# Will this change to a Trainium2 kernel pass its check?

The kernel runs 3 model parts in a row (eva02, sana, gemma270) on the 8 cores of one Trainium2 chip. It is written with Tile and Bass and kept as a source tree under src/, which a build step joins into one file. The check builds it, runs it in the instruction-level simulator with the race detector on, and compares the outputs with a reference. The source before the change passes.

## The change

~~~diff
--- a/src/common/arena.py
+++ b/src/common/arena.py
@@ -1,7 +1,7 @@
 from concourse import mybir
 F32, BF16 = mybir.dt.float32, mybir.dt.bfloat16
 SLOT, SLOTS = 7168, 14
-SIZES = {"consts": 5120, "rows": 5120, "cache": 34816, "land": 19200, "work": 48128, "ring": SLOTS * SLOT}
+SIZES = {"consts": 5696, "rows": 5120, "cache": 34816, "land": 19200, "work": 47552, "ring": SLOTS * SLOT}
 REGIONS, TOTAL = {}, 0
 for _name, _size in SIZES.items():
     REGIONS[_name] = (TOTAL, _size)
--- a/src/common/env.py
+++ b/src/common/env.py
@@ -10,13 +10,14 @@
         self.tc, self.arena, self.ins, self.nc = tc, arena, ins, tc.nc
         self.lanes, self.stream, self.consts = Lanes(tc), Stream(tc, arena), Consts(tc, arena)
         e, s, g = (lambda n: ins["eva02_" + n]), (lambda n: ins["sana_" + n]), (lambda n: ins["gemma270_" + n])
-        self.vec_a = Vectors(tc, arena, "vec_a", 1856, [("e_" + n, e(n)) for n in ("g_a", "b_a", "g_m", "b_m", "g_hid", "b_hid", "b_q", "b_k", "b_v")]
+        self.vec_n = Vectors(tc, arena, "vec_n", 3392, [("e_" + n, e(n)) for n in ("g_a", "b_a")])
+        self.vec_a = Vectors(tc, arena, "vec_a", 1856, [("e_" + n, e(n)) for n in ("g_m", "b_m", "g_hid", "b_hid", "b_q", "b_k", "b_v")]
                              + [("g_" + n, g(n)) for n in ("g_a", "g_a2", "g_m", "g_m2", "g_qn", "g_kn")] + [("g_" + n, g(n)[0, :]) for n in ("cos", "sin")])
         self.vec_b = Vectors(tc, arena, "vec_b", 2624, [("s_" + n, s(n)) for n in ("g_a", "b_a", "g_m", "b_m", "b_q", "b_mup")])
         self.rows = RowBias(tc, arena, "rows", "rows", 0, 2496, [
             ("e_b_down", 0, 0, e("b_down")), ("s_b_mdown", 0, 1344, s("b_mdown")), ("e_b_up", 32, 0, e("b_up")), ("s_b_v", 32, 1344, s("b_v")),
             ("e_b_o", 64, 0, e("b_o")), ("s_b_o", 64, 1344, s("b_o")), ("e_b_gate", 96, 0, e("b_gate")), ("s_b_k", 96, 1344, s("b_k"))])
-        self.sems, self.norms = {}, {n: scratch(arena, n, 3392 + 256 * i) for i, n in enumerate(NORMS)}
+        self.sems, self.norms = {}, {n: scratch(arena, n, 4160 + 256 * i) for i, n in enumerate(NORMS)}
     def sem(self, name):
         if name not in self.sems:
             self.sems[name] = self.tc.alloc_semaphore(name)
--- a/src/common/stream.py
+++ b/src/common/stream.py
@@ -8,9 +8,15 @@
         self.filled = [tc.alloc_semaphore(f"filled{i}") for i in range(SLOTS)]
         self.level = [0] * SLOTS
         self.slots = [arena.place(f"slot{i}", [128, SLOT // 2], BF16, "ring", i * SLOT) for i in range(SLOTS)]
+        self.fences = {}
         self.loads, self.issued, self.taken, self.credit, self.target = [], 0, 0, {}, {}
     def add(self, loads):
         self.loads += loads
+    def fence(self, name):
+        self.fences[name] = len(self.loads)
+    def lift(self, name, s, lane, count):
+        del self.fences[name]
+        self.pump(s, after=(lane, count))
     def slot(self, n):
         return self.slots[n % SLOTS]
     def view(self, n):
@@ -26,7 +32,7 @@
     def pump(self, s, upto=None, after=None):
         if after:
             self.nc.sync.wait_ge(after[0].sem, after[1])
-        while self.issued < min(upto or len(self.loads), len(self.loads)):
+        while self.issued < min([upto or len(self.loads), len(self.loads), *self.fences.values()]):
             n = self.issued
             if n >= SLOTS:
                 if n - SLOTS not in self.credit:
--- a/src/common/vectors.py
+++ b/src/common/vectors.py
@@ -11,8 +11,7 @@
         self.landed, self.total = tc.alloc_semaphore(name), 0
     def load(self, s, queue, clear):
         if clear:
-            n = s.dve.sig(self.nc.vector.memset(self.rows[:], 0.0))
-            queue.wait_ge(s.dve.sem, n)
+            queue.wait_ge(s.dve.sem, s.dve.sig(self.nc.vector.memset(self.rows[:], 0.0)))
         s.uses(self.rows)
         for key, vec in self.entries:
             at, full = self.col[key], vec.shape[0] // 128
@@ -24,7 +23,7 @@
                 self.total += 16
     def transpose(self, s, ident, ready, bank):
         s.pe.wait_dma(self.landed, self.total)
-        s.pe.wait(s.dve, ready)
+        s.pe.wait(s.dve, max(ready, s.dve.n))
         ps = self.arena.bank16(bank)[:, 0:self.n]
         n = s.pe.sig(self.nc.tensor.transpose(ps, self.rows[0:self.n, :], ident[0:self.n, 0:self.n]))
         s.dve.wait(s.pe, n)
--- a/src/eva02/attention.py
+++ b/src/eva02/attention.py
@@ -8,9 +8,10 @@
     warm = lambda bank, n: spin(env.nc, s, env.arena, bank, env.consts.ident, t["raw"][:, K, 0:512], n, [])
     for u in ((K, 0), (K, 1), (Q, 0)):
         pr.matmuls(u, range(4))
-    for u in ((K, 0), (K, 1), (Q, 0)):
-        pr.finish(u, range(4, 8))
+    pr.finish((K, 0), range(4, 8))
+    pr.finish((K, 1), range(4, 8))
     pr.turn((K, 0))
+    pr.finish((Q, 0), range(4, 8))
     pr.turn((K, 1))
     env.stream.pump(s, 14, after=(s.pe, pr.last))
     pr.matmuls((V, 0), range(4))
@@ -41,22 +42,17 @@
     mx.read[3] = [pr.read["val", 0]]
     s.pe.wait(*pr.turned[Q, 1])
     mx.prepare(0)
+    rows = mx.rows(0, 6)
     mix.open(0, mx.read[0] + mx.read[1])
     warm(7, 3)
-    rows = mx.rows(0, 6)
-    warm(7, 4)
     s.pe.wait(*pr.read["val", 1])
     def between(r):
         mx.unit(4 + r // 2, r % 2, 3)
-        if r < 2:
-            warm(4, 2)
     end = mix.chunk(0, 2, rows, between)
     mx.prepare(1)
-    s.pe.wait(*mix.s_read[0][0])
-    warm(0, 4)
+    rows = mx.rows(1, 6)
     mix.open(1, [])
-    rows = mx.rows(1, 6)
-    warm(7, 4)
+    warm(7, 3)
     mix.divide(0, 2, end, on_act=False)
     end = mix.chunk(1, 3, rows, between=lambda r: warm(7, 2) if r < 2 else None)
     for i in range(2):
--- a/src/eva02/hidden.py
+++ b/src/eva02/hidden.py
@@ -1,5 +1,6 @@
 from src.common.ops import ADD, FN, MULT, SUB
 from src.common.turn import Turner
+from src.common.warm import spin
 def scalars(env, s, t):
     nc, m = env.nc, (env.norms["e_h"], env.norms["e_p"])
     s.dve.sig(nc.vector.tensor_copy(t["stat_all"][:, 0], t["stat"][:]))
@@ -30,6 +31,7 @@
 def down_partner(env, s, t):
     nc, ar = env.nc, env.arena
     m, ready = scalars(env, s, t)
+    spin(nc, s, ar, 6, env.consts.ident, t["h2T"][:].rearrange("p a b -> p (a b)")[:, 0:512], 14, [])
     par = turned(env, s, t, 1, m[1], ready[1], [4, 5], [], (s.act, s.dve))
     par.pair(0)
     par.pair(1)
@@ -38,6 +40,8 @@
     for k in range(11):
         if k % 3 == 0:
             loads.append(env.stream.take(s))
+            if k == 0:
+                env.stream.lift("stats", s, s.pe, s.pe.n)
         if k % 2 == 0 and k // 2 + 2 < 6:
             par.pair(k // 2 + 2)
         elif k % 2:
@@ -52,7 +56,7 @@
     s.hold(s.act, s.act.sig(nc.scalar.copy(t["part_out"][:, 0:512], ar.bank(0))), t["part_out"], ar.pairs[0])
     s.dve.wait(s.pe, last[1])
     s.hold(s.dve, s.dve.sig(nc.vector.tensor_copy(t["part_out"][:, 512:1024], ar.bank(1))), t["part_out"], ar.pairs[0])
-    s.uses(t["hid"], t["hidT"], env.consts.half, env.vec_a.cols, *ar.pairs[2:])
+    s.uses(t["h2T"], t["hid"], t["hidT"], env.consts.half, env.vec_a.cols, *ar.pairs[2:])
     return loads
 def down_own(env, s, t, loads):
     last = {}
--- a/src/eva02/mlp_in.py
+++ b/src/eva02/mlp_in.py
@@ -28,9 +28,9 @@
     nc, ar, xh, v, pair = env.nc, env.arena, t["xh"], env.vec_a, env.arena.pairs[0]
     q = [norm.apply(xh[:, i * 256:i * 256 + 256], pair[:, i * 256:i * 256 + 256]) for i in range(4)]
     tiles = [(xh[:, k * 128:k * 128 + 128], q[k // 2], v("e_g_m", k), v("e_b_m", k), t["h2T"][:, k, :]) for k in range(8)]
-    got = Turner(nc, s, ar, env.consts.ident, tiles, [2, 3], lanes=(s.act, s.dve)).all()
-    for x in got[-1], got[-3]:
-        s.hold(*x, t["h2T"], ar.pairs[1])
+    got = Turner(nc, s, ar, env.consts.ident, tiles, [2, 3, 6, 7], lanes=(s.act, s.dve)).all()
+    for i, x in enumerate(got[1::2]):
+        s.hold(*x, t["h2T"], ar.pairs[(1, 1, 3, 3)[i]])
     s.act.wait(*q[3])
     a = s.act.sig(nc.scalar.copy(t["x2"][:], pair[:, :]))
     s.hold(s.act, a, pair, t["x2"])
--- a/src/eva02/own_norm.py
+++ b/src/eva02/own_norm.py
@@ -3,28 +3,30 @@
 from src.common.warm import spin
 def run(env, s, t, g):
     nc, c, x, xh = env.nc, env.consts, t["x_own"], t["xh"]
+    nc.scalar.preload_act_table_set("abs_reciprocal_sqrt_and_small")
     nc.sync.dma_start(out=x[:], in_=g("x")[:, :]).then_inc(env.sem("x_own"), 16)
+    env.vec_n.load(s, nc.scalar, False)
     c.load(nc.scalar)
-    env.vec_a.load(s, nc.scalar, True)
+    for i, n in enumerate(("cos", "sin")):
+        nc.scalar.dma_start(out=t["angles"][:, i], in_=g(n)[:, :].rearrange("(t p) c -> p t c", p=128)).then_inc(env.sem("angles"), 16)
     env.stream.pump(s, 1)
-    for i, n in enumerate(("cos", "sin")):
-        nc.sync.dma_start(out=t["angles"][:, i], in_=g(n)[:, :].rearrange("(t p) c -> p t c", p=128)).then_inc(env.sem("angles"), 16)
-    env.vec_b.load(s, nc.scalar, True)
-    env.rows.load(nc.scalar)
-    nc.scalar.preload_act_table_set("abs_reciprocal_sqrt_and_small")
+    env.vec_a.load(s, nc.sync, True)
+    env.vec_b.load(s, nc.sync, True)
+    env.rows.load(nc.sync)
     ready = c.make(s)
     norm = RowNorm(env, s, "e_a", 1e-6)
     s.dve.wait_dma(env.sem("x_own"), 16)
     norm.chunk(x[:, 0:512])
     norm.chunk(x[:, 512:1024])
     norm.finish()
-    v = env.vec_a
+    v = env.vec_n
     v.transpose(s, c.ident, ready, 7)
     s.act.wait(s.dve, v.ready)
     s.dve.wait(s.dve, v.ready)
+    before = [(s.dve, s.dve.n)]
     quarters = [norm.apply(xh[:, i * 256:i * 256 + 256], x[:, i * 256:i * 256 + 256]) for i in range(4)]
     tiles = [(xh[:, k * 128:k * 128 + 128], quarters[k // 2], v("e_g_a", k), v("e_b_a", k), (t["hT_a"], t["hT_b"])[k // 4][:, k % 4, :]) for k in range(8)]
-    got = Turner(nc, s, env.arena, c.ident, tiles, [0, 1, 2, 3], lanes=(s.act, s.dve)).all()
+    got = Turner(nc, s, env.arena, c.ident, tiles, [0, 1, 2, 3], before, lanes=(s.act, s.dve)).all()
     for k in (1, 3, 5, 7):
         s.hold(*got[k], (t["hT_a"], t["hT_b"])[k // 4])
     s.uses(x, xh, t["angles"], env.rows.tile, *(env.arena.pairs[i] for i in (0, 1, 3)))
@@ -35,7 +37,8 @@
     for i in range(2):
         for h in range(2):
             n = s.pool.sig(nc.gpsimd.tensor_copy(ex[:, i, :, h], t["angles"][:, i].unsqueeze(3).to_broadcast([128, 8, 32, 2])))
-    spin(nc, s, ar, 6, c.ident, c.half[:].rearrange("p a b -> p (a b)"), 8, [])
+    spin(nc, s, ar, 6, c.ident, c.half[:].rearrange("p a b -> p (a b)"), 10, [])
+    env.vec_a.transpose(s, c.ident, 0, 7)
     env.vec_b.transpose(s, c.ident, 0, 7)
     s.pe.wait(s.pool, n)
     for i in range(2):
@@ -45,6 +48,6 @@
         s.act.wait(s.pe, p)
         a = s.act.sig(nc.scalar.copy(t["trig"][:, i], ar.bank16(4 + i)))
     nc.scalar.preload_act_table_set("natural_log_exp_and_others")
-    spin(nc, s, ar, 6, c.ident, t["expand"][:, 0, 0:512], 24, [])
+    spin(nc, s, ar, 6, c.ident, t["expand"][:, 0, 0:512], 30, [])
     s.uses(t["expand"], t["angles"], t["trig"], c.half, ar.pairs[2], ar.pairs[3])
 
--- a/src/eva02/plan.py
+++ b/src/eva02/plan.py
@@ -9,7 +9,7 @@
     "probs": ([128, 6, 2, 512], BF16, "work", 23552),
     "recip": ([128, 512], F32, "work", 35840),
     "x_own": ([128, 1024], BF16, "work", 39936),
-    "xh": ([128, 1024], BF16, "work", 41984),
+    "xh": ([128, 1024], BF16, "work", 37888),
     "hT_a": ([128, 4, 128], BF16, "work", 44032),
     "hT_b": ([128, 4, 128], BF16, "work", 45056),
     "x2": ([128, 1024], F32, "work", 0),
--- a/src/gemma270/mlp.py
+++ b/src/gemma270/mlp.py
@@ -1,4 +1,4 @@
-from src.common.ops import ADD, FN, MULT, X
+from src.common.ops import ADD, FN, MULT
 from src.gemma270.project import bc
 from src.gemma270.rms import rstd, scale
 def norm(env, s, t):
@@ -45,11 +45,16 @@
     return s.dve.sig(nc.vector.tensor_copy(t["part"][:], ar.bank(5)[:, 0:80]))
 def final(env, s, t):
     nc, ar, v, y = env.nc, env.arena, env.vec_a, t["y_sum"]
-    n = s.dve.sig(nc.vector.tensor_reduce(out=y[:].rearrange("p k c -> p (k c)"), in_=t["parts"][:].rearrange("p r f -> p f r"), axis=X, op=ADD))
-    s.dve.wait(s.dve, n)
-    n = s.dve.sig(nc.vector.tensor_tensor(out=t["sq"][:], in0=y[:].rearrange("p k c -> p (k c)"), in1=y[:].rearrange("p k c -> p (k c)"), op=MULT))
+    for r in range(8):
+        x = nc.tensor.matmul(ar.bank(7)[:, 0:80], env.consts.ident, t["parts"][:, r, :], start=r == 0, stop=r == 7)
+    p = s.pe.sig(x)
+    s.dve.wait(s.pe, p)
+    s.act.wait(s.pe, p)
+    s.dve.sig(nc.vector.tensor_copy(y[:].rearrange("p k c -> p (k c)"), ar.bank(7)[:, 0:80]))
+    s.act.wait(s.dve, s.dve.n)
+    n = s.act.sig(nc.scalar.activation(out=t["sq"][:], in_=ar.bank(7)[:, 0:80], func=FN.Square))
     sq = t["sq"][:].rearrange("p (k c) -> p k c", k=5)
-    r = rstd(env, s, [sq[:, k] for k in range(5)], 6, t["r_m"][:], 640, (s.dve, n))
+    r = rstd(env, s, [sq[:, k] for k in range(5)], 6, t["r_m"][:], 640, (s.act, n))
     g = v.cols[:, v.col["g_g_m2"]:v.col["g_g_m2"] + 5].unsqueeze(2)
     tmp = t["h_n"][:].rearrange("p (k c) -> p k c", k=5)
     n = scale(env, s, y[:], y[:], bc(t["r_m"][:].unsqueeze(1), [128, 5, 16]), bc(g, [128, 5, 16]), tmp, r)
--- a/src/gemma270/plan.py
+++ b/src/gemma270/plan.py
@@ -8,12 +8,12 @@
     ("p_T", [128, 2, 18, 4], BF16), ("sums", [128, 8], F32), ("mix_g", [128, 4, 2, 2], BF16), ("r_o", [128, 2], F32),
     ("y_n", [128, 10], F32), ("x2_g", [128, 5, 2], F32), ("r_m", [128, 16], F32),
     ("h_n", [128, 80], F32), ("h2_g", [128, 5, 16], BF16), ("ge", [128, 2, 16], F32), ("hid_g", [128, 2, 16], BF16),
-    ("part", [128, 80], F32), ("y_sum", [128, 5, 16], F32), ("out_T", [128, 5, 16], BF16),
+    ("part", [128, 80], BF16), ("y_sum", [128, 5, 16], F32), ("out_T", [128, 5, 16], BF16),
     ("out_g", [128, 640], BF16),
 ]
 def plan():
     out = {"KT": ([128, 2, 2, 2176], BF16, "cache", 17408), "V": ([128, 2, 17, 256], BF16, "cache", 0),
-           "x_in": ([128, 8, 10], BF16, "land", 15712), "x2_all": ([128, 8, 10], F32, "land", 15872), "parts": ([128, 8, 80], F32, "land", 16192)}
+           "x_in": ([128, 8, 10], BF16, "land", 15712), "x2_all": ([128, 8, 10], F32, "land", 15872), "parts": ([128, 8, 80], BF16, "land", 16192)}
     at = 39808
     for name, shape, dt in SMALL:
         size = 4 if dt == F32 else 2
--- a/src/gemma270/project.py
+++ b/src/gemma270/project.py
@@ -16,16 +16,16 @@
     nc, ar, h = env.nc, env.arena, t["h"]
     (a, wa), (b, wb), (c, wkv) = (env.stream.take(s) for _ in range(3))
     s.pe.wait(s.dve, ready)
-    for k in range(5):
-        v = nc.tensor.matmul(ar.bank(2)[0:2, 0:256], h[:, k, :], wkv[:, 1, k, :], start=k == 0, stop=k == 4)
-    p_v = s.pe.sig(v)
     for m in range(10):
         for k in range(5):
             w = (wa[:, k] if k < 3 else wb[:, k - 3])[:, m * 128:m * 128 + 128] if m < 8 else wkv[:, 0, k, m % 2 * 128:m % 2 * 128 + 128]
             v = nc.tensor.matmul(ar.bank(1)[:, 2 * m:2 * m + 2], w, h[:, k, :], start=k == 0, stop=k == 4)
     p = s.pe.sig(v)
+    for k in range(5):
+        v = nc.tensor.matmul(ar.bank(2)[0:2, 0:256], h[:, k, :], wkv[:, 1, k, :], start=k == 0, stop=k == 4)
+    p_v = s.pe.sig(v)
     for n in (a, b, c):
-        env.stream.give(s, n, p)
+        env.stream.give(s, n, p_v)
     s.act.wait(s.pe, p)
     q = s.act.sig(nc.scalar.activation(out=t["sq_qk"][:], in_=ar.bank(1)[:, 0:20], func=FN.Square))
     s.act.wait(s.pe, p_v)
--- a/src/sana/attend.py
+++ b/src/sana/attend.py
@@ -31,7 +31,7 @@
         cols = slice(n * 384, n * 384 + 384)
         env.rows.open(c.ones, ar.bank(5 + n)[:, 0:384], "s_b_o", cols)
         nc.tensor.matmul(ar.bank(5 + n)[:, 0:384], c.ident, t["y"][:, cols], start=False, stop=False)
-    spin(nc, s, ar, 4, c.ident, t["hT_s"][:].rearrange("p a b -> p (a b)")[:, 0:512], 4, [])
+    spin(nc, s, ar, 4, c.ident, t["hT_s"][:].rearrange("p a b -> p (a b)")[:, 0:512], 6, [])
 def gather_states(env, s, t):
     nc, ar, bd = env.nc, env.arena, t["bd"]
     ps = ar.bank(3)[:, 0:297].rearrange("p (j f) -> p j f", f=33)
--- a/src/sana/enter.py
+++ b/src/sana/enter.py
@@ -16,9 +16,10 @@
     s.act.wait(s.dve, a)
     c = s.act.sig(nc.scalar.copy(x[:, 1024:1152], x[:, 0:128]))
     s.hold(s.act, c, x)
+    before = [(s.act, s.act.n), (s.dve, s.dve.n)]
     q = [norm.apply(xh[:, i * 256:i * 256 + 256], x[:, i * 256:i * 256 + 256]) for i in range(4)]
     tiles = [(xh[:, k % 8 * 128:k % 8 * 128 + 128], q[k % 8 // 2], v("s_g_a", k), v("s_b_a", k), t["hT_s"][:, k, :]) for k in range(9)]
-    return Turner(nc, s, ar, env.consts.ident, tiles, [6, 7, 3], [(s.act, s.act.n), (s.dve, s.dve.n)], lanes=(s.act, s.dve)).all()
+    return Turner(nc, s, ar, env.consts.ident, tiles, [6, 7, 3], before, lanes=(s.act, s.dve)).all()
 def keys_values(env, s, t, h):
     nc, ar, c = env.nc, env.arena, env.consts
     for w in h[0:1] + h[5:6]:
--- a/src/sana/layer.py
+++ b/src/sana/layer.py
@@ -2,16 +2,19 @@
 from src.eva02 import hidden
 from src.gemma270 import cache, hand
 from src.sana import attend, enter, mlp
+def attend_pe(s):
+    return s.pe.n
 def attention(env, s, t):
     q = attend.query(env, s, t)
     attend.open_residual(env, s, t)
-    cache.turn_keys(env, s, t, 2, [4])
+    cache.turn_keys(env, s, t, 2, [3, 4], lanes=(s.act, s.dve))
+    bd = attend.gather_states(env, s, t)
+    env.stream.lift("states", s, s.pe, attend_pe(s))
     hand.prepare(env, s, t)
-    bd = attend.gather_states(env, s, t)
     mx = attend.mix(env, s, t, q, bd)
     norm = mlp.out_projection(env, s, t, mx)
-    cache.turn_keys(env, s, t, 3, [0, 1, 2], [(s.dve, s.dve.n)])
-    h2, x3 = mlp.second_norm(env, s, t, norm)
+    free = cache.turn_keys(env, s, t, 3, [0, 1, 2])
+    h2, x3 = mlp.second_norm(env, s, t, norm, free)
     for x in h2[-1], h2[-2]:
         s.hold(*x, t["h2T_s"])
     s.hold(*x3, t["x3"])
@@ -41,6 +44,7 @@
             src = env.arena.bank((6, 7, 0)[n])[:, 0:384]
             v = lane.sig(nc.scalar.copy(t["part_s"][:, cols], src) if lane is s.act else nc.vector.tensor_copy(t["part_s"][:, cols], src))
             s.hold(lane, v, t["part_s"], env.arena.pairs[3], env.arena.pairs[0])
+        nc.scalar.preload_act_table_set("abs_reciprocal_sqrt_and_small")
         s.hold(*own[11], env.arena.pairs[1], env.arena.pairs[0])
         s.hold(*par[11], env.arena.pairs[1], env.arena.pairs[2], t["hidT_s"])
         s.uses(t["h2T_s"], t["h2T_s_par"], env.vec_b.cols)
--- a/src/sana/mlp.py
+++ b/src/sana/mlp.py
@@ -15,13 +15,13 @@
     for n, _ in loads:
         env.stream.give(s, n, p)
     norm.finish()
+    spin(nc, s, ar, 0, env.consts.ident, t["mixT"][:].rearrange("p a b -> p (a b)")[:, 0:512], 4, [])
     return norm
-def second_norm(env, s, t, norm):
+def second_norm(env, s, t, norm, free):
     nc, ar, xh, v = env.nc, env.arena, t["xh_s"], env.vec_b
-    spin(nc, s, ar, 3, env.consts.ident, t["mixT"][:].rearrange("p a b -> p (a b)")[:, 0:512], 6, [(s.act, s.act.n), (s.dve, s.dve.n - 4)])
     q = [norm.apply(xh[:, n * 384:n * 384 + 384], ar.bank(5 + n)[:, 0:384]) for n in range(3)]
     tiles = [(xh[:, k * 128:k * 128 + 128], q[k // 3], v("s_g_m", k), v("s_b_m", k), t["h2T_s"][:, k, :]) for k in range(9)]
-    got = Turner(nc, s, ar, env.consts.ident, tiles, [3, 4], lanes=(s.act, s.dve)).all()
+    got = Turner(nc, s, ar, env.consts.ident, tiles, [3, 4, 0, 1, 2], free, lanes=(s.act, s.dve)).all()
     s.act.wait(*q[2])
     for n in range(3):
         a = s.act.sig(nc.scalar.copy(t["x3"][:, n * 384:n * 384 + 384], ar.bank(5 + n)[:, 0:384]))
--- a/src/schedule.py
+++ b/src/schedule.py
@@ -16,10 +16,13 @@
     st.add(gemma_loads.keys(g, 0))
     st.add(eva[10:])
     st.add(gemma_loads.keys(g, 1))
-    st.add(sana[:9])
+    st.add(sana[:5])
+    st.fence("stats")
+    st.add(sana[5:9])
     st.add(gemma_loads.keys(g, 2))
     st.add(sana[9:12])
     st.add(gemma_loads.keys(g, 3))
+    st.fence("states")
     st.add(sana[12:])
     st.add(gemma_loads.weights(g))
 def run(env, outs):
@@ -34,7 +37,7 @@
         y0.store(ex)
         sana_layer.mlp_sections(env, t, ex)
         y1.send(ex)
+        y1.store(ex)
         gemma_layer.attention_section(env, t, ex)
-        y1.store(ex)
         gemma_layer.mlp_sections(env, t, ex, outs[2])
 
~~~

## Review

The diff calls cache.turn_keys with a lanes argument and takes a returned value named free in src/sana/layer.py, while the diff leaves the definition of turn_keys untouched. Where is turn_keys defined, what are its parameters, and which lines call it and gather_states?

~~~text
$ grep -rnE 'turn_keys|gather_states|\.lift\(|\.fence\(|hand\.prepare|def prepare|second_norm|out_projection' src
src/sana/layer.py:8:    cache.turn_keys(env, s, t, 2, [4])
src/sana/layer.py:9:    hand.prepare(env, s, t)
src/sana/layer.py:10:    bd = attend.gather_states(env, s, t)
src/sana/layer.py:12:    norm = mlp.out_projection(env, s, t, mx)
src/sana/layer.py:13:    cache.turn_keys(env, s, t, 3, [0, 1, 2], [(s.dve, s.dve.n)])
src/sana/layer.py:14:    h2, x3 = mlp.second_norm(env, s, t, norm)
src/sana/mlp.py:5:def out_projection(env, s, t, mx):
src/sana/mlp.py:19:def second_norm(env, s, t, norm):
src/sana/enter.py:68:    cache.turn_keys(env, s, t, 1, [4, 5], lanes=(s.act,))
src/sana/attend.py:35:def gather_states(env, s, t):
src/gemma270/hand.py:11:def prepare(env, s, t):
src/gemma270/layer.py:13:        leave.residual(env, s, t, leave.out_projection(env, s, t, n))
src/gemma270/leave.py:4:def out_projection(env, s, t, ready):
src/gemma270/cache.py:8:def turn_keys(env, s, t, i, banks, free=(), lanes=None):
src/eva02/layer.py:24:        cache.turn_keys(env, s, t, 0, [2, 3], lanes=(s.act, s.dve))
src/eva02/scores.py:18:    def prepare(self, ch):
src/eva02/mlp_in.py:12:def out_projection(env, s, t):
src/eva02/mlp_in.py:27:def second_norm(env, s, t, norm):
src/eva02/mlp_in.py:40:    second_norm(env, s, t, out_projection(env, s, t))
~~~

The grep put turn_keys at src/gemma270/cache.py:8 with parameters i, banks, free=() and lanes=None, and its four callers in src/eva02/layer.py, src/sana/enter.py and src/sana/layer.py. It did not show the body. What does turn_keys return, which PSUM banks and lanes does it use, and does it wait for the last readers of those banks?

~~~text
$ cat -n src/gemma270/cache.py | sed -n '1,60p'
1	from src.gemma270.loads import KEY_TILES
2	def load_values(env, s, t, lane, n):
3	    nc = env.nc
4	    nc.sync.wait_ge(lane.sem, n)
5	    for b in range(2):
6	        nc.sync.dma_start(out=t["V"][:, b], in_=env.ins["gemma270_v_past"][b, 0].rearrange("(p t) e -> p t e", p=128)).then_inc(env.sem("values"), 16)
7	    s.uses(t["V"])
8	def turn_keys(env, s, t, i, banks, free=(), lanes=None):
9	    nc, ar = env.nc, env.arena
10	    b, t0, t1 = KEY_TILES[i]
11	    load, w = env.stream.take(s)
12	    lanes, read, n = lanes or (s.act,), {}, 0
13	    for j in range(2):
14	        for a in range(t0, t1, 4):
15	            z, bank, lane = min(a + 4, t1), banks[n % len(banks)], lanes[n % len(lanes)]
16	            for x in read.get(bank, free):
17	                s.pe.wait(*x)
18	            for k in range(a, z):
19	                v = nc.tensor.transpose(ar.bank16(bank)[:, (k - a) * 128:(k - a) * 128 + 128], w[:, k - t0, j * 128:j * 128 + 128], env.consts.ident)
20	            p = s.pe.sig(v)
21	            lane.wait(s.pe, p)
22	            dst, src = t["KT"][:, b, j, a * 128:z * 128], ar.bank16(bank)[:, 0:(z - a) * 128]
23	            read[bank] = [(lane, lane.sig(nc.scalar.copy(dst, src) if lane is s.act else nc.vector.tensor_copy(dst, src)))]
24	            n += 1
25	    env.stream.give(s, load, p)
26	    s.uses(t["KT"])
27	    return [x for r in read.values() for x in r]
~~~

The file shows that turn_keys returns the last copy of each bank (line 27), that first use of a bank waits on free alone (line 16), and that an empty free gives no wait. The new call in src/sana/layer.py uses banks 3 and 4 with lanes act and dve, drops its return value, then calls gather_states, whose diff context names bank 3. What waits do src/sana/attend.py's gather_states, mix and open_residual hold on banks 3, 4 and 0 to 2?

~~~text
$ cat -n src/sana/attend.py | sed -n '1,75p'
1	from src.common.ops import ADD, FN, MAX, MULT
2	from src.common.turn import Turner
3	from src.common.warm import spin
4	def query(env, s, t):
5	    nc, ar, v = env.nc, env.arena, env.vec_b
6	    loads = [env.stream.take(s) for _ in range(3)]
7	    got = []
8	    for m in range(9):
9	        ps = ar.bank(m // 4)[:, m % 4 * 128:m % 4 * 128 + 128]
10	        for k in range(9):
11	            w = nc.tensor.matmul(ps, loads[k // 3][1][:, k % 3, m * 128:m * 128 + 128], t["hT_s"][:, k, :], start=k == 0, stop=k == 8)
12	        if m % 4 < 3 and m < 8:
13	            continue
14	        p = s.pe.sig(w)
15	        lane = (s.act, s.dve)[m // 4 % 2]
16	        lane.wait(s.pe, p)
17	        for i in range(m // 4 * 4, m + 1):
18	            src = ar.bank(m // 4)[:, i % 4 * 128:i % 4 * 128 + 128]
19	            if lane is s.act:
20	                x = nc.scalar.activation(out=t["qT"][:, i, :], in_=src, func=FN.Relu, bias=v("s_b_q", i), scale=1.0)
21	            else:
22	                x = nc.vector.tensor_scalar(out=t["qT"][:, i, :], in0=src, scalar1=v("s_b_q", i), scalar2=0.0, op0=ADD, op1=MAX)
23	            got.append((lane, lane.sig(x)))
24	    for n, _ in loads:
25	        env.stream.give(s, n, p)
26	    return got
27	def open_residual(env, s, t):
28	    nc, ar, c = env.nc, env.arena, env.consts
29	    env.rows.wait(s)
30	    for n in range(3):
31	        cols = slice(n * 384, n * 384 + 384)
32	        env.rows.open(c.ones, ar.bank(5 + n)[:, 0:384], "s_b_o", cols)
33	        nc.tensor.matmul(ar.bank(5 + n)[:, 0:384], c.ident, t["y"][:, cols], start=False, stop=False)
34	    spin(nc, s, ar, 4, c.ident, t["hT_s"][:].rearrange("p a b -> p (a b)")[:, 0:512], 4, [])
35	def gather_states(env, s, t):
36	    nc, ar, bd = env.nc, env.arena, t["bd"]
37	    ps = ar.bank(3)[:, 0:297].rearrange("p (j f) -> p j f", f=33)
38	    for r in range(8):
39	        v = nc.tensor.matmul(ar.bank(3)[:, 0:297], env.consts.ident, t["every"][:, r, :], start=r == 0, stop=r == 7)
40	    p = s.pe.sig(v)
41	    got = []
42	    for q in range(4):
43	        lane = (s.dve, s.act)[q // 2]
44	        lane.wait(s.pe, p)
45	        r = slice(q * 32, q * 32 + 32)
46	        for dst, src in ((bd[r, :, q * 32:q * 32 + 32], ps[r, :, 0:32]), (bd[r, :, 128 + q:129 + q], ps[r, :, 32:33])):
47	            n = lane.sig(nc.vector.tensor_copy(dst, src) if lane is s.dve else nc.scalar.copy(dst, src))
48	        got.append((lane, n))
49	    return got
50	def mix(env, s, t, q, bd):
51	    nc, ar = env.nc, env.arena
52	    for w in bd:
53	        s.pe.wait(*w)
54	    ready = []
55	    for b in range(3):
56	        ps = ar.bank(b)[:, 0:396].rearrange("p (j f) -> p j f", f=132)
57	        for w in (q[3], q[7], q[8])[b:b + 1]:
58	            s.pe.wait(*w)
59	        for j in range(3):
60	            s.pe.wait(*q[3 * b + j])
61	            v = nc.tensor.matmul(ps[:, j], t["qT"][:, 3 * b + j, :], t["bd"][:, 3 * b + j, :], start=True, stop=True)
62	        p = s.pe.sig(v)
63	        s.dve.wait(s.pe, p)
64	        rd = t["rden"][:, b].rearrange("p (j h) -> p j h", h=4)
65	        n = s.dve.sig(nc.vector.tensor_scalar(out=rd, in0=ps[:, :, 128:132], scalar1=1e-6, scalar2=None, op0=ADD))
66	        s.dve.wait(s.dve, n)
67	        n = s.dve.sig(nc.vector.reciprocal(out=rd, in_=rd))
68	        s.dve.wait(s.dve, n)
69	        out = t["mix_s"][:, b * 384:b * 384 + 384].rearrange("p (j h e) -> p j h e", j=3, h=4)
70	        src = ps[:, :, 0:128].rearrange("p j (h e) -> p j h e", h=4)
71	        ready.append((s.dve, s.dve.sig(nc.vector.tensor_tensor(out=out, in0=src, in1=rd.unsqueeze(3).to_broadcast([128, 3, 4, 32]), op=MULT))))
72	    tiles = [(t["mix_s"][:, k * 128:k * 128 + 128], ready[k // 3], None, None, t["mixT"][:, k, :]) for k in range(9)]
73	    return Turner(nc, s, ar, env.consts.ident, tiles, [3, 4], bd, lanes=(s.act, s.dve)).all()
~~~

gather_states states no wait before its matmul on bank 3 at line 39, and mix waits for bd at lines 52-53. Hazards now named: bank 3 overwritten before turn_keys' act copy has read it; banks 0 to 2 in turn_keys 3 without the dropped free; fence against take order; arena bytes; the BF16 parts. What sits between these calls in src/sana/layer.py, and who readies every?

~~~text
$ cat -n src/sana/layer.py | sed -n '1,60p'
1	from src.common.ops import ADD
2	from src.eva02 import hidden
3	from src.gemma270 import cache, hand
4	from src.sana import attend, enter, mlp
5	def attention(env, s, t):
6	    q = attend.query(env, s, t)
7	    attend.open_residual(env, s, t)
8	    cache.turn_keys(env, s, t, 2, [4])
9	    hand.prepare(env, s, t)
10	    bd = attend.gather_states(env, s, t)
11	    mx = attend.mix(env, s, t, q, bd)
12	    norm = mlp.out_projection(env, s, t, mx)
13	    cache.turn_keys(env, s, t, 3, [0, 1, 2], [(s.dve, s.dve.n)])
14	    h2, x3 = mlp.second_norm(env, s, t, norm)
15	    for x in h2[-1], h2[-2]:
16	        s.hold(*x, t["h2T_s"])
17	    s.hold(*x3, t["x3"])
18	    s.uses(*(t[n] for n in ("xh_s", "hT_s", "every", "qT", "bd", "mix_s", "mixT", "rden", "y")))
19	    s.uses(env.consts.half, env.vec_b.cols, env.rows.tile, *env.arena.pairs)
20	def enter_section(env, t, ex, loads):
21	    with env.lanes.section("s_enter") as s:
22	        enter.run(env, s, t, hidden.down_own(env, s, t, loads))
23	    ex.gather("states", t["every"][:], t["state"][:])
24	    env.stream.settle()
25	def attention_section(env, t, ex):
26	    with env.lanes.section("s_attention") as s:
27	        attention(env, s, t)
28	    ex.to_partner("h2_s", t["h2T_s_par"][:], t["h2T_s"][:])
29	    env.stream.settle()
30	def mlp_sections(env, t, ex):
31	    section, nc = env.lanes.section, env.nc
32	    with section("s_up") as s:
33	        nc.scalar.preload_act_table_set("gelu_apprx_tanh_and_others")
34	        up, down = [], []
35	        own = mlp.up(env, s, t, 0, t["h2T_s"], up, (0, 1, 2), [], False)
36	        par = mlp.up(env, s, t, 1, t["h2T_s_par"], up, (3, 4, 5), [], True)
37	        done = mlp.down(env, s, t, 1, down, (6, 7, 0), par, False, [own[3]])
38	        for n in range(3):
39	            cols, lane = slice(n * 384, n * 384 + 384), (s.dve, s.act, s.dve)[n]
40	            lane.wait(s.pe, done[n])
41	            src = env.arena.bank((6, 7, 0)[n])[:, 0:384]
42	            v = lane.sig(nc.scalar.copy(t["part_s"][:, cols], src) if lane is s.act else nc.vector.tensor_copy(t["part_s"][:, cols], src))
43	            s.hold(lane, v, t["part_s"], env.arena.pairs[3], env.arena.pairs[0])
44	        s.hold(*own[11], env.arena.pairs[1], env.arena.pairs[0])
45	        s.hold(*par[11], env.arena.pairs[1], env.arena.pairs[2], t["hidT_s"])
46	        s.uses(t["h2T_s"], t["h2T_s_par"], env.vec_b.cols)
47	    ex.to_partner("part_s", t["part_s_in"][:], t["part_s"][:])
48	    env.stream.settle()
49	    with section("s_down") as s:
50	        done = mlp.down(env, s, t, 0, down, (1, 2, 3), None, True, [])
51	        for n, _ in down:
52	            env.stream.give(s, n, done[2])
53	        x = s.dve.sig(nc.vector.tensor_tensor(out=t["x3"][:], in0=t["x3"][:], in1=t["part_s_in"][:], op=ADD))
54	        y = []
55	        s.dve.wait(s.dve, x)
56	        for n in range(3):
57	            cols = slice(n * 384, n * 384 + 384)
58	            s.dve.wait(s.pe, done[n])
59	            y.append((s.dve, s.dve.sig(nc.vector.tensor_tensor(out=t["y1"][:, cols], in0=t["x3"][:, cols], in1=env.arena.bank(1 + n)[:, 0:384], op=ADD))))
60	        s.hold(*y[2], t["y1"])
~~~

In the listing hand.prepare stands between turn_keys and gather_states (line 9), and the diff moves it behind gather_states, so that nothing stands between the two; every is filled by ex.gather at line 23; the lines do not show how a section orders lanes. From s.pe.wait, s.pe.sig and KEY_TILES in cache.py: where are the lane classes, the waits, the arena checks, and what tile ranges does KEY_TILES hold?

~~~text
$ grep -rnE 'KEY_TILES =|class Lane|def (sig|wait|wait_dma|hold|uses|section|place|settle|take|give)\(|wait_ge|self\.n (=|\+=)|assert |raise ' src
src/common/rowbias.py:12:    def wait(self, s):
src/common/norm.py:7:        self.nc, self.s, self.m, self.eps, self.n = env.tc.nc, s, env.norms[site], env.consts.eps[eps], 0
src/common/norm.py:10:        i, self.n = self.n, self.n + 1
src/common/arena.py:14:    def place(self, name, shape, dtype, region, at):
src/common/arena.py:19:        assert at % 32 == 0 and at + size <= length, (name, region, at, size, length)
src/common/stream.py:28:            self.nc.sync.wait_ge(after[0].sem, after[1])
src/common/stream.py:36:                    self.nc.sync.wait_ge(lane.sem, count)
src/common/stream.py:44:    def take(self, s):
src/common/stream.py:50:    def give(self, s, n, count):
src/common/stream.py:54:    def settle(self):
src/common/lanes.py:2:class Lane:
src/common/lanes.py:5:    def sig(self, inst):
src/common/lanes.py:7:        self.n += 1
src/common/lanes.py:9:    def wait(self, other, n):
src/common/lanes.py:12:            self.eng.wait_ge(other.sem, n)
src/common/lanes.py:13:    def wait_dma(self, sem, n):
src/common/lanes.py:14:        self.eng.wait_ge(sem, n)
src/common/lanes.py:21:    def hold(self, lane, n, *tensors):
src/common/lanes.py:23:    def uses(self, *tensors):
src/common/lanes.py:33:class Lanes:
src/common/lanes.py:39:    def section(self, name):
src/common/vectors.py:8:        self.n = n
src/common/vectors.py:15:            queue.wait_ge(s.dve.sem, n)
src/gemma270/cache.py:4:    nc.sync.wait_ge(lane.sem, n)
src/gemma270/loads.py:2:KEY_TILES = ((0, 0, 9), (0, 9, 17), (1, 0, 9), (1, 9, 17))
src/build.py:87:            assert isinstance(n.ctx, ast.Load) and n.lineno == n.end_lineno, f"{at}: not supported"
src/build.py:181:    def place(name):
src/eva02/mixing.py:26:        self.n += 1
~~~

KEY_TILES[2] is (1, 0, 9): chunks start at 0, 4 and 8 for two j, so n runs 0 to 5; n=4 goes to bank 3 and act, n=5 to bank 4, where PE waits for n=3 on dve alone. From s.pe.wait and s.pe.sig: do src/common/lanes.py's wait, sig or section put any order between PE and act that cache.py and attend.py do not state?

~~~text
$ cat -n src/common/lanes.py | sed -n '1,60p'
1	from contextlib import contextmanager
2	class Lane:
3	    def __init__(self, eng, sem):
4	        self.eng, self.sem, self.n, self.seen = eng, sem, 0, {}
5	    def sig(self, inst):
6	        inst.then_inc(self.sem, 1)
7	        self.n += 1
8	        return self.n
9	    def wait(self, other, n):
10	        if n > self.seen.get(id(other), 0):
11	            self.seen[id(other)] = n
12	            self.eng.wait_ge(other.sem, n)
13	    def wait_dma(self, sem, n):
14	        self.eng.wait_ge(sem, n)
15	class Section:
16	    def __init__(self, nc, sems):
17	        self.pe, self.act, self.dve, self.pool = (
18	            Lane(e, s) for e, s in zip((nc.tensor, nc.scalar, nc.vector, nc.gpsimd), sems)
19	        )
20	        self.done, self.all, self.late = {}, [], []
21	    def hold(self, lane, n, *tensors):
22	        self.done.setdefault((lane.sem, n), []).extend(t[:] for t in tensors)
23	    def uses(self, *tensors):
24	        self.all.extend(tensors)
25	    def close(self):
26	        for tensor, given in self.late:
27	            if not given():
28	                self.all.append(tensor)
29	        lanes = [x for x in (self.pe, self.act, self.dve, self.pool) if x.n]
30	        for x in lanes:
31	            self.hold(x, x.n, *self.all)
32	        return self.done
33	class Lanes:
34	    def __init__(self, tc):
35	        self.tc = tc
36	        self.sets = [[tc.alloc_semaphore(f"{e}{i}") for e in ("pe", "act", "dve", "pool")] for i in range(2)]
37	        self.turn = 0
38	    @contextmanager
39	    def section(self, name):
40	        s = Section(self.tc.nc, self.sets[self.turn])
41	        self.turn ^= 1
42	        done = {}
43	        with self.tc.tile_critical(name=name, done=done):
44	            yield s
45	            done.update(s.close())
~~~

The earlier looks left the fences unopened: lift in the diff waits on the sync queue and pumps, and the grep put take, give and settle at lines 44 to 54. From fence and lift in the diff: does take in src/common/stream.py make PE wait for act, and can a take outrun a fence that has not been lifted?

~~~text
$ cat -n src/common/stream.py | sed -n '1,60p'
1	from src.common.arena import BF16, SLOTS, SLOT
2	class Load:
3	    def __init__(self, shape, parts):
4	        self.shape, self.parts = shape, parts
5	class Stream:
6	    def __init__(self, tc, arena):
7	        self.nc, self.arena = tc.nc, arena
8	        self.filled = [tc.alloc_semaphore(f"filled{i}") for i in range(SLOTS)]
9	        self.level = [0] * SLOTS
10	        self.slots = [arena.place(f"slot{i}", [128, SLOT // 2], BF16, "ring", i * SLOT) for i in range(SLOTS)]
11	        self.loads, self.issued, self.taken, self.credit, self.target = [], 0, 0, {}, {}
12	    def add(self, loads):
13	        self.loads += loads
14	    def slot(self, n):
15	        return self.slots[n % SLOTS]
16	    def view(self, n):
17	        shape = self.loads[n].shape
18	        size = 1
19	        for d in shape:
20	            size *= d
21	        flat = self.slot(n)[:, 0:size]
22	        if len(shape) == 1:
23	            return flat
24	        names = " ".join("abc"[:len(shape)])
25	        return flat.rearrange(f"p ({names}) -> p {names}", **dict(zip("abc", shape)))
26	    def pump(self, s, upto=None, after=None):
27	        if after:
28	            self.nc.sync.wait_ge(after[0].sem, after[1])
29	        while self.issued < min(upto or len(self.loads), len(self.loads)):
30	            n = self.issued
31	            if n >= SLOTS:
32	                if n - SLOTS not in self.credit:
33	                    return
34	                lane, count = self.credit[n - SLOTS]
35	                if lane is not None:
36	                    self.nc.sync.wait_ge(lane.sem, count)
37	            view = self.view(n)
38	            for pick, src in self.loads[n].parts:
39	                self.nc.sync.dma_start(out=pick(view), in_=src).then_inc(self.filled[n % SLOTS], 16)
40	                self.level[n % SLOTS] += 16
41	            self.target[n] = self.level[n % SLOTS]
42	            s.uses(self.slot(n))
43	            self.issued += 1
44	    def take(self, s):
45	        n = self.taken
46	        self.taken += 1
47	        s.pe.wait_dma(self.filled[n % SLOTS], self.target[n])
48	        s.late.append((self.slot(n), lambda: n in self.credit))
49	        return n, self.view(n)
50	    def give(self, s, n, count):
51	        self.credit[n] = (s.pe, count)
52	        s.hold(s.pe, count, self.slot(n))
53	        self.pump(s)
54	    def settle(self):
55	        self.credit = {n: (None, 0) for n in self.credit}
56	def by_rows(src, k0, k1, pick=lambda v: v, cols=None, step=1):
57	    src = src[:, :] if cols is None else src[:, cols]
58	    out = []
59	    for k in range(k0, k1, step):
60	        n = min(step, k1 - k)
~~~

lanes.py shows that wait adds at most one wait_ge on its own engine, for the other lane's semaphore, and sig one increment; stream.py's take gives PE a wait on filled alone. Neither adds an order of PE behind act that the calls do not state, so bank 3 stays open to the overwrite. Memory is next: the diff cuts work to 47552, and arena.py:19 asserts on region size. From the SMALL hunk in src/gemma270/plan.py, starting at 39808: does that list still fit?

~~~text
$ cat -n src/gemma270/plan.py | sed -n '1,30p'
1	from src.common.ops import BF16, F32
2	SMALL = [
3	    ("turn_c", [128, 2, 5, 2], F32), ("mask", [128, 8], BF16), ("k_new", [128, 2, 128], BF16), ("hand", [128, 8, 5, 2], BF16), ("sq", [128, 80], BF16), ("r_x", [128, 2], F32),
4	    ("h", [128, 5, 2], BF16), ("tmp", [128, 10], F32), ("sq_qk", [128, 20], BF16), ("r_qk", [128, 10], F32),
5	    ("qk_n", [128, 5, 2, 2], F32), ("qk_u", [128, 5, 2, 2], F32), ("qk_w", [128, 5, 2, 2], F32), ("q_T", [128, 4, 2, 2], BF16),
6	    ("v_new", [128, 256], BF16), ("m_part", [128, 8], BF16),
7	    ("m_one", [128, 1], F32), ("m_diag", [128, 8], BF16), ("m_all", [128, 8], F32), ("s_sub", [128, 8, 18], F32),
8	    ("p_T", [128, 2, 18, 4], BF16), ("sums", [128, 8], F32), ("mix_g", [128, 4, 2, 2], BF16), ("r_o", [128, 2], F32),
9	    ("y_n", [128, 10], F32), ("x2_g", [128, 5, 2], F32), ("r_m", [128, 16], F32),
10	    ("h_n", [128, 80], F32), ("h2_g", [128, 5, 16], BF16), ("ge", [128, 2, 16], F32), ("hid_g", [128, 2, 16], BF16),
11	    ("part", [128, 80], F32), ("y_sum", [128, 5, 16], F32), ("out_T", [128, 5, 16], BF16),
12	    ("out_g", [128, 640], BF16),
13	]
14	def plan():
15	    out = {"KT": ([128, 2, 2, 2176], BF16, "cache", 17408), "V": ([128, 2, 17, 256], BF16, "cache", 0),
16	           "x_in": ([128, 8, 10], BF16, "land", 15712), "x2_all": ([128, 8, 10], F32, "land", 15872), "parts": ([128, 8, 80], F32, "land", 16192)}
17	    at = 39808
18	    for name, shape, dt in SMALL:
19	        size = 4 if dt == F32 else 2
20	        for n in shape[1:]:
21	            size *= n
22	        if at + size > 48128:
23	            at = 0
24	        out[name] = (shape, dt, "work", at)
25	        at += -(-size // 32) * 32
26	    return out
~~~

A section's body runs inside a tile_critical block (src/common/lanes.py:43), whose inner ordering those lines do not show. From that call and from the act copy against the PE matmul in bank 3: where do the libraries report races, and do those lines treat PSUM like SBUF?

~~~text
$ grep -rnE '[Rr]ace (detect|condition)|data race|detect_race|race_detect|PSUM.*race|race.*(PSUM|psum)|def tile_critical' lib/concourse
(library or docs, not printed)
~~~

SMALL runs from 39808, rounded to 32 bytes each, and with the smaller part ends at 45728, under 47552, so it fits. At lib/concourse/bass.py:1412 the parameter detect_race_conditions has the default True; the detector's PSUM handling was not shown. From the xh hunk in src/eva02/plan.py: which tiles lie in work, consts and land near the moved bytes, and does any pass 47552?

~~~text
$ grep -rnE '"work", ?[34][0-9]{4}|"consts", ?[0-9]+|"land", ?1[0-9]{4}|NORMS =|scratch\(' src
src/sana/plan.py:15:    "h2T_s": ([128, 9, 128], BF16, "work", 31360),
src/sana/plan.py:16:    "hidT_s": ([128, 2, 12, 128], BF16, "work", 33664),
src/sana/plan.py:19:    "h2T_s_par": ([128, 9, 128], BF16, "land", 11104),
src/sana/plan.py:20:    "part_s_in": ([128, 1152], BF16, "land", 13408),
src/common/norm.py:2:def scratch(arena, name, at):
src/common/consts.py:13:        self.full = arena.place("tables_f", [128, 2, 128], F32, "consts", 0)
src/common/consts.py:14:        self.half = arena.place("tables_b", [128, 3, 128], BF16, "consts", 1024)
src/common/consts.py:15:        self.small = arena.place("small", [128, 8], F32, "consts", 1792)
src/common/env.py:7:NORMS = ("e_a", "e_m", "e_h", "e_p", "s_a", "s_m")
src/common/env.py:19:        self.sems, self.norms = {}, {n: scratch(arena, n, 3392 + 256 * i) for i, n in enumerate(NORMS)}
src/gemma270/plan.py:16:           "x_in": ([128, 8, 10], BF16, "land", 15712), "x2_all": ([128, 8, 10], F32, "land", 15872), "parts": ([128, 8, 80], F32, "land", 16192)}
src/eva02/plan.py:10:    "recip": ([128, 512], F32, "work", 35840),
src/eva02/plan.py:11:    "x_own": ([128, 1024], BF16, "work", 39936),
src/eva02/plan.py:12:    "xh": ([128, 1024], BF16, "work", 41984),
src/eva02/plan.py:13:    "hT_a": ([128, 4, 128], BF16, "work", 44032),
src/eva02/plan.py:14:    "hT_b": ([128, 4, 128], BF16, "work", 45056),
~~~

This look turns to the detector itself, since lib/concourse/race_detector.pyi, the stub of its Rust part, appeared in the earlier list from lib/concourse. From the act copy n=4 of bank 3 and the PE matmul that follows it: do the stub's lines say that a read and a later write of PSUM by two engines without a semaphore between them is a race?

~~~text
$ grep -rnE 'PSUM|psum|[Ss]emaphore|WAR|read|write|class |def ' lib/concourse/race_detector.pyi
(library or docs, not printed)
~~~

The plan rows have xh at 41984; the diff moves it to 37888, where it fills the gap between recip and x_own; six norms of 256 bytes from 4160 end at 5696, which fits consts. The stub makes unordered access of one PSUM bank by two engines in one quadrant a PsumBankConflict, reads included. From the BF16 part and parts hunk: do the exchange lines fix F32 for their buffers, which would stop the build first?

~~~text
$ grep -rnE '"part"|"parts"|def (gather|to_partner|send|store|everyone|partner)|dram_tensor|F32.*(ex|gather)|\.dtype' src
src/sana/attend.py:35:def gather_states(env, s, t):
src/common/outputs.py:5:        self.rows = env.nc.dram_tensor(name + "_rows", [1024, width], BF16)
src/common/outputs.py:6:    def send(self, ex):
src/common/outputs.py:8:    def store(self, ex):
src/common/exchange.py:4:NAMES = ("h_a", "h_b", "mix", "h2", "stats", "part", "states", "h2_s", "part_s", "tokens", "x2", "parts", "y0", "y1")
src/common/exchange.py:9:    def gather(self, name, out, in_, pattern="R p f -> S p R f"):
src/common/exchange.py:21:    def to_partner(self, name, out, in_):
src/common/exchange.py:37:    return [t[n][:] for n in ("all_a", "all_b", "own", "h2T_par", "stat_par", "part_in", "every", "h2T_s_par", "part_s_in", "x_in", "x2_all", "parts")]
src/gemma270/layer.py:24:    ex.gather("parts", t["parts"][:], t["part"][:])
src/gemma270/mlp.py:45:    return s.dve.sig(nc.vector.tensor_copy(t["part"][:], ar.bank(5)[:, 0:80]))
src/gemma270/mlp.py:48:    n = s.dve.sig(nc.vector.tensor_reduce(out=y[:].rearrange("p k c -> p (k c)"), in_=t["parts"][:].rearrange("p r f -> p f r"), axis=X, op=ADD))
src/gemma270/plan.py:11:    ("part", [128, 80], F32), ("y_sum", [128, 5, 16], F32), ("out_T", [128, 5, 16], BF16),
src/gemma270/plan.py:16:           "x_in": ([128, 8, 10], BF16, "land", 15712), "x2_all": ([128, 8, 10], F32, "land", 15872), "parts": ([128, 8, 80], F32, "land", 16192)}
src/eva02/layer.py:27:    ex.to_partner("part", t["part_in"][:], t["part_out"][:])
~~~

The printed exchange lines show no fixed F32 buffer, but the body of gather was not opened, so the BF16 part and parts stay open and of low weight. The hazard that fires on lines read is PSUM bank 3 in the attention function of src/sana/layer.py. The question left for the check is whether that overlap, or something earlier, is reported first.

## Verdict

1. The change gives turn_keys 2 banks [3, 4] with lanes act and dve, and puts gather_states directly behind it. 2. Before, turn_keys 2 used bank 4 alone (src/sana/layer.py:8), so its copies never met gather_states' bank 3. 3. KEY_TILES[2] = (1, 0, 9) gives three chunks for each of two j, n = 0 to 5. By cache.py:15, chunks 0, 2, 4 use bank 3 and act; 1, 3, 5 use bank 4 and dve. Before chunk 5, PE waits for chunk 3's dve copy only (line 16). Nothing in turn_keys makes PE wait for act's copy of chunk 4. 4. gather_states then starts a matmul on bank 3 (attend.py:37-39) with no wait stated; the returned copies are dropped. lanes.py:5-12 adds no hidden order, and lift waits on the sync queue, not PE. The bd waits in mix come later (attend.py:52-53). The stub's PsumBankConflict covers this access pair. 5. Memory closes: SMALL ends at 45728 under 47552; norms end at 4160 + 6*256 = 5696; xh fills 37888 to 39936. 6. Open, lower weight: fences against take order (KeyError if a load is not issued), BF16 parts through the exchange, banks 0 to 2 without free in turn_keys 3, moved vector loads. 7. The bank 3 overwrite weighs most: data race.

Forecast: data race.

## The check

~~~text
tile_stack_eva02_sana_gemma270.py: 42 modules, 1644 lines
E   concourse.bass_interp.WorkerRaceCondition: Worker process crashed during simulation: 2 (exit code 1), 3 (exit code 1), 7 (exit code 1)
E   Worker 2 raised bass_rust.PsumBankConflict: PSUM bank conflict (core 1): PE WRITE(pair1) and the earlier Activation READ(pair1) both use PSUM bank 3, partitions 0-31, and nothing orders them: the earlier instruction is Activation instruction #92 and engine PE is only synchronized with Activation instructions through #91. Two engines may not access one 2048-byte PSUM bank within the same 32-partition quadrant at the same time, reads included and whether or not their bytes overlap (here partitions 0-127 on Activation and 0-127 on PE): the bank is one single-ported RAM per partition and the hardware does not arbitrate. On trn2 the NEFF runs to completion and NRT reports TRAINIUM_NC_ERROR_TYPE_PSUM_COLLISION (NRT_EXEC_COMPLETED_WITH_ERR, code 1004), a colliding read can return corrupted data and a colliding Activation or DVE write is mostly dropped; measured for every pairing of a PE write, an Activation read or write and a DVE read or write in one block, clean across quadrants and across banks. Order the two with a semaphore wait, or put them on different banks. (neuron-cc's schedul
E   Prior Instruction I-3788 : ACT TensorCopy wait:S[pe1]>=44 out=[dt.bfloat16@timed_kernel/KT_188_set+7040:[[8704, 128], [1, 512]]] in=[dt.bfloat16@pair1_set+1024:[[2048, 128], [1, 512]]]  update:S[act1]++1 layer=timed_kernel
E   Current Instruction I-3793 :  PE Matmult wait:S[DMAHOSTGEN3_88]>=32 out=[dt.float32@pair1_set+512:[[1024, 128], [1, 297]]] in=[dt.bfloat16@timed_kernel/every_175_set:[[2376, 128], [1, 297]], dt.bfloat16@timed_kernel/tables_b_109_set:[[384, 128], [1, 128]]] start_tensor_calc=True stop_tensor_calc=False tile_size=(128, 128) tile_position=(0, 0)  layer=timed_kernel
E   Prior READ AP: PhysicalAccessPattern(ap=[[2048, 128], [1, 512]], offset=1024, dtype=dt.bfloat16, dynamic_ap_info=None, memref='pair1', memsetref='pair1_set', shape_register=None, bass_ap=None)
E   Current WRITE AP: PhysicalAccessPattern(ap=[[1024, 128], [1, 297]], offset=512, dtype=dt.float32, dynamic_ap_info=None, memref='pair1', memsetref='pair1_set', shape_register=None, bass_ap=None)
E   Prior Instruction Traceback:
E     File "test_sim_stack_eva02_sana_gemma270.py", line 1161, in test_tile_stack_eva02_sana_gemma270
E       _rtest()
E     File "test_sim_stack_eva02_sana_gemma270.py", line 867, in test_tile_stack_eva02_sana_gemma270
E       _ret = tile_stack_eva02_sana_gemma270_kernel(tc, ins, outs)
E     File "src/main.py:17, in tile_stack_eva02_sana_gemma270_kernel
E       schedule__run(common_env__Env(tc, common_arena__Arena(tc.nc, ctx), ins), outs)
E     File "src/schedule.py:36, in schedule__run
E       sana_layer__attention_section(env, t, ex)
E     File "src/sana/layer.py:30, in sana_layer__attention_section
E       sana_layer__attention(env, s, t)
E     File "src/sana/layer.py:10, in sana_layer__attention
E       gemma270_cache__turn_keys(env, s, t, 2, [3, 4], lanes=(s.act, s.dve))
E     File "src/gemma270/cache.py:23, in gemma270_cache__turn_keys
E       read[bank] = [(lane, lane.sig(nc.scalar.copy(dst, src) if lane is s.act else nc.vector.tensor_copy(dst, src)))]
E   Current Instruction Traceback:
E     File "test_sim_stack_eva02_sana_gemma270.py", line 1161, in test_tile_stack_eva02_sana_gemma270
E       _rtest()
E     File "test_sim_stack_eva02_sana_gemma270.py", line 867, in test_tile_stack_eva02_sana_gemma270
E       _ret = tile_stack_eva02_sana_gemma270_kernel(tc, ins, outs)
E     File "src/main.py:17, in tile_stack_eva02_sana_gemma270_kernel
E       schedule__run(common_env__Env(tc, common_arena__Arena(tc.nc, ctx), ins), outs)
E     File "src/schedule.py:36, in schedule__run
E       sana_layer__attention_section(env, t, ex)
E     File "src/sana/layer.py:30, in sana_layer__attention_section
E       sana_layer__attention(env, s, t)
E     File "src/sana/layer.py:11, in sana_layer__attention
E       bd = sana_attend__gather_states(env, s, t)
E     File "src/sana/attend.py:39, in sana_attend__gather_states
E       v = nc.tensor.matmul(ar.bank(3)[:, 0:297], env.consts.ident, t["every"][:, r, :], start=r == 0, stop=r == 7)
E   (The other workers' errors are in this exception's `raised`, and on stderr.)
1 failed
~~~

## Finding the cause

The message names PE at src/sana/attend.py:39 writing bank 3 with nothing ordering it behind Activation #92, the copy at src/gemma270/cache.py:23, PE being synchronized with Activation only through #91. The change also moved hand.prepare behind gather_states, and src/gemma270/hand.py:11 came up in the first grep. Which banks and lanes does prepare use, and would it meet bank 3 or 4 there?

~~~text
$ cat -n src/gemma270/hand.py | sed -n '1,50p'
1	from src.common.ops import ADD, MULT
2	def turn_last_rows(env, s, t, ready, bank, free):
3	    nc, ar = env.nc, env.arena
4	    for w in ready + free:
5	        s.pe.wait(*w)
6	    for k in range(5):
7	        v = nc.tensor.transpose(ar.bank16(bank)[:, k * 128:k * 128 + 128], t["y1"][:, k * 128:k * 128 + 128], env.consts.ident)
8	    s.dve.wait(s.pe, s.pe.sig(v))
9	    src = ar.bank16(bank)[:, 0:640].rearrange("p (k t) -> p k t", k=5)[:, :, 112:128].rearrange("p k (s b) -> p s k b", b=2)
10	    s.hold(s.dve, s.dve.sig(nc.vector.tensor_copy(t["hand"][:], src)), t["hand"])
11	def prepare(env, s, t):
12	    nc, v, c = env.nc, env.vec_a, env.consts
13	    one = v.cols[:, v.col["g_g_a"]:v.col["g_g_a"] + 20]
14	    n = s.dve.sig(nc.vector.tensor_scalar(out=one, in0=one, scalar1=1.0, scalar2=None, op0=ADD))
15	    mul = lambda out, a, b, k=1.0: s.dve.sig(nc.vector.tensor_scalar(out=out, in0=a, scalar1=b, scalar2=k, op0=MULT, op1=MULT))
16	    for key, heads in (("g_g_qn", slice(0, 4)), ("g_g_kn", slice(4, 5))):
17	        n_h = heads.stop - heads.start
18	        at = v.col[key]
19	        lo_hi = v.cols[:, at:at + 2].unsqueeze(1).to_broadcast([128, n_h, 2])
20	        mul(t["turn_c"][:, 0, heads, :], lo_hi, v("g_cos"))
21	        mul(t["turn_c"][:, 1, heads, 0:1], v.cols[:, at + 1:at + 2].unsqueeze(1).to_broadcast([128, n_h, 1]), v("g_sin"), -1.0)
22	        mul(t["turn_c"][:, 1, heads, 1:2], v.cols[:, at:at + 1].unsqueeze(1).to_broadcast([128, n_h, 1]), v("g_sin"))
23	    for b in range(2):
24	        col = c.ident[:, b:b + 1].to_broadcast([128, 4])
25	        s.dve.sig(nc.vector.tensor_scalar(out=t["mask"][:, 4 * b:4 * b + 4], in0=col, scalar1=30000.0, scalar2=-30000.0, op0=MULT, op1=ADD))
26	    n = s.dve.sig(nc.vector.memset(t["k_new"][:], 0.0))
27	    s.uses(v.cols, t["turn_c"], t["mask"], t["k_new"])
28	    return n
~~~

This look follows the same section onward: the change gives out_projection a new spin on bank 0 and second_norm the banks 3, 4, 0, 1, 2 with free. Which waits stand in the changed src/sana/mlp.py before those banks are written, so that a patch for bank 3 does not leave a second overlap in this section?

~~~text
$ cat -n src/sana/mlp.py | sed -n '1,35p'
1	from src.common.norm import RowNorm
2	from src.common.ops import ADD, FN
3	from src.common.turn import Turner
4	from src.common.warm import spin
5	def out_projection(env, s, t, mx):
6	    nc, ar = env.nc, env.arena
7	    norm = RowNorm(env, s, "s_m", 1e-5)
8	    loads = [env.stream.take(s) for _ in range(3)]
9	    for n in range(3):
10	        for k in range(9):
11	            s.pe.wait(*mx[k])
12	            v = nc.tensor.matmul(ar.bank(5 + n)[:, 0:384], t["mixT"][:, k, :], loads[k // 3][1][:, k % 3, n * 384:n * 384 + 384], start=False, stop=k == 8)
13	        p = s.pe.sig(v)
14	        norm.chunk(ar.bank(5 + n)[:, 0:384], (s.pe, p))
15	    for n, _ in loads:
16	        env.stream.give(s, n, p)
17	    norm.finish()
18	    spin(nc, s, ar, 0, env.consts.ident, t["mixT"][:].rearrange("p a b -> p (a b)")[:, 0:512], 4, [])
19	    return norm
20	def second_norm(env, s, t, norm, free):
21	    nc, ar, xh, v = env.nc, env.arena, t["xh_s"], env.vec_b
22	    q = [norm.apply(xh[:, n * 384:n * 384 + 384], ar.bank(5 + n)[:, 0:384]) for n in range(3)]
23	    tiles = [(xh[:, k * 128:k * 128 + 128], q[k // 3], v("s_g_m", k), v("s_b_m", k), t["h2T_s"][:, k, :]) for k in range(9)]
24	    got = Turner(nc, s, ar, env.consts.ident, tiles, [3, 4, 0, 1, 2], free, lanes=(s.act, s.dve)).all()
25	    s.act.wait(*q[2])
26	    for n in range(3):
27	        a = s.act.sig(nc.scalar.copy(t["x3"][:, n * 384:n * 384 + 384], ar.bank(5 + n)[:, 0:384]))
28	    return got, (s.act, a)
29	def up(env, s, t, tile, src, loads, banks, free, give):
30	    nc, ar, v, got, width = env.nc, env.arena, env.vec_b, [], lambda m: 128 if m < 11 else 32
31	    for w in free:
32	        s.pe.wait(*w)
33	    for k in range(9):
34	        if k % 2 == 0 and len(loads) < 5:
35	            loads.append(env.stream.take(s))
~~~

This look follows the free argument of Turner, which the change adds in second_norm and which mix already fills with bd; the class has not been opened. From the name Turner: which lines of src/common/turn.py show when free is waited for, and for which banks?

~~~text
$ grep -rnE . src/common/turn.py
1:from src.common.ops import ADD, FN, MULT
2:class Turner:
3:    def __init__(self, nc, s, arena, ident, tiles, banks, free=(), lanes=None):
4:        self.nc, self.s, self.arena, self.ident, self.tiles, self.banks = nc, s, arena, ident, tiles, banks
5:        self.got, self.readers, self.free, self.lanes = [], {}, free, lanes or (s.dve, s.act)
6:    def pair(self, i):
7:        nc, s, bank = self.nc, self.s, self.banks[i % len(self.banks)]
8:        for w in self.readers.get(bank, self.free):
9:            s.pe.wait(*w)
10:        part = self.tiles[2 * i:2 * i + 2]
11:        for j, (src, ready, *_) in enumerate(part):
12:            s.pe.wait(*ready)
13:            p = src.shape[-1]
14:            v = nc.tensor.transpose(self.arena.bank16(bank)[0:p, j * 128:j * 128 + 128], src, self.ident)
15:        n = s.pe.sig(v)
16:        lane = self.lanes[i % len(self.lanes)]
17:        lane.wait(s.pe, n)
18:        for j, (src, ready, g, b, dst) in enumerate(part):
19:            ps = self.arena.bank16(bank)[0:src.shape[-1], j * 128:j * 128 + 128]
20:            if lane is s.act:
21:                v = nc.scalar.activation(out=dst, in_=ps, func=FN.Identity, scale=g, bias=b) if g is not None else nc.scalar.copy(dst, ps)
22:            elif g is not None:
23:                v = nc.vector.tensor_scalar(out=dst, in0=ps, scalar1=g, scalar2=b, op0=MULT, op1=ADD)
24:            else:
25:                v = nc.vector.tensor_copy(dst, ps)
26:            self.got.append((lane, lane.sig(v)))
27:        self.readers[bank] = [self.got[-1]]
28:    def all(self):
29:        for i in range(-(-len(self.tiles) // 2)):
30:            self.pair(i)
31:        return self.got
~~~

The looks showed that prepare works on dve alone and touches no PSUM bank; out_projection waits for mx[k] before the matmul of each k, and so for every entry ahead of the bank 0 spin; and Turner waits for free at the first use of each bank. Bank 3 in gather_states is the gap seen. Does the check pass once gather_states waits for the key copies?

The message names PE's matmul at src/sana/attend.py:39 writing bank 3 with nothing ordering it behind the read by Activation #92, the key copy at src/gemma270/cache.py:23. The change calls turn_keys 2 with banks [3, 4] and lanes act and dve, then gather_states at once. KEY_TILES[2] gives six chunks; chunk 4 lands in bank 3 and is copied by act, chunk 5 in bank 4 waits on dve for chunk 3 only. PE has therefore waited on act through chunk 2, which is #91, and not for chunk 4 before that matmul. turn_keys returns these last copies, but the call drops them, and gather_states waits for none of them. The old call used bank 4 alone. The banks argument [3, 4] in src/sana/layer.py set it off.

~~~diff
--- a/src/sana/attend.py
+++ b/src/sana/attend.py
@@ -32,8 +32,10 @@
         env.rows.open(c.ones, ar.bank(5 + n)[:, 0:384], "s_b_o", cols)
         nc.tensor.matmul(ar.bank(5 + n)[:, 0:384], c.ident, t["y"][:, cols], start=False, stop=False)
     spin(nc, s, ar, 4, c.ident, t["hT_s"][:].rearrange("p a b -> p (a b)")[:, 0:512], 6, [])
-def gather_states(env, s, t):
+def gather_states(env, s, t, free):
     nc, ar, bd = env.nc, env.arena, t["bd"]
+    for w in free:
+        s.pe.wait(*w)
     ps = ar.bank(3)[:, 0:297].rearrange("p (j f) -> p j f", f=33)
     for r in range(8):
         v = nc.tensor.matmul(ar.bank(3)[:, 0:297], env.consts.ident, t["every"][:, r, :], start=r == 0, stop=r == 7)
--- a/src/sana/layer.py
+++ b/src/sana/layer.py
@@ -7,8 +7,8 @@
 def attention(env, s, t):
     q = attend.query(env, s, t)
     attend.open_residual(env, s, t)
-    cache.turn_keys(env, s, t, 2, [3, 4], lanes=(s.act, s.dve))
-    bd = attend.gather_states(env, s, t)
+    keys = cache.turn_keys(env, s, t, 2, [3, 4], lanes=(s.act, s.dve))
+    bd = attend.gather_states(env, s, t, keys)
     env.stream.lift("states", s, s.pe, attend_pe(s))
     hand.prepare(env, s, t)
     mx = attend.mix(env, s, t, q, bd)
~~~

The PsumBankConflict on bank 3 between turn_keys and gather_states should go away, since PE now waits for the act copy of chunk 4 and the dve copy of chunk 5. The check likely passes; a later fault in the BF16 parts remains possible, as the run stopped before them.

~~~text
tile_stack_eva02_sana_gemma270.py: 42 modules, 1646 lines
Relative error of output 0 in the simulator: 4.787e-03
Relative error of output 1 in the simulator: 4.311e-03
Relative error of output 2 in the simulator: 5.671e-03
1 passed
~~~

The fix was run again with one part left out at a time (lines of the changed kernel):
- src/sana/attend.py:35: needed; without it: E   TypeError: sana_attend__gather_states() takes 3 positional arguments but 4 were given
- src/sana/attend.py:37: needed; without it: E   concourse.bass_interp.WorkerRaceCondition: Worker process crashed during simulation: 2 (exit code 1), 5 (exit code 1)
- src/sana/layer.py:10: needed; without it: E   TypeError: sana_attend__gather_states() missing 1 required positional argument: 'free'

## Why

In src/sana/layer.py the change calls turn_keys 2 with banks [3, 4] and lanes act and dve, drops its return value and calls gather_states next. In src/gemma270/cache.py act copies chunk 4 out of bank 3; before chunk 5, in bank 4, PE waits for dve's copy of chunk 3. The matmul at src/sana/attend.py:39 then writes bank 3 with no wait for act's copy. The failing run reported PsumBankConflict there: PE was synchronized only through Activation #91, not #92. With the returned copies awaited in gather_states the check passed; without that loop it raised WorkerRaceCondition. The runs do not separate act's copy from dve's.

In these runs, gather_states' bank 3 write failed behind an unawaited act copy from that bank, and held where turn_keys 2 used bank 4 alone or PE first waited for its returned copies.

Read before the verdict: src/gemma270/cache.py:1-60, src/sana/attend.py:1-75, src/sana/layer.py:1-60, src/common/lanes.py:1-60, src/common/stream.py:1-60, src/gemma270/plan.py:1-30.
